# Will this change to a Trainium2 kernel pass its check?

The kernel runs 3 model parts in a row (loftr, citri, dsdec) on the 8 cores of one Trainium2 chip. It is written with Tile and Bass and kept as a source tree under src/, which a build step joins into one file. The check builds it, runs it in the instruction-level simulator with the race detector on, and compares the outputs with a reference. The source before the change passes.

## The change

~~~diff
--- a/src/citri/conv.py
+++ b/src/citri/conv.py
@@ -2,8 +2,8 @@
 from src.common.ops import OP, spread
 from src.common.gemm import product
 BANKS = (0, 1, 7)
-def diagonals(k, n, blocks):
-    k.nc.gpsimd.wait_ge(k.act, n.act)
+def diagonals(k, n, act, blocks):
+    k.nc.gpsimd.wait_ge(k.act, act)
     for b in blocks:
         taps = k.a.vc2[:, 0:88].rearrange("p (j b) -> p j b", b=8)[:, :, b]
         k.nc.gpsimd.affine_select(out=k.a.diag[:, b], in_=spread(taps, 2, 128), compare_op=OP.is_equal, fill=0.0, base=0,
--- a/src/citri/load.py
+++ b/src/citri/load.py
@@ -11,8 +11,7 @@
     consts.rows(k.nc.sync, k.small.citri, k.a.vr2b, [k.ins["citri_" + v] for v in ("g_a0", "b_a0", "b_up0", "b_down0", "b_sq0", "b_ex0", "ls0")])
 def taps(k, n):
     k.nc.tensor.wait_ge(k.small.taps, 16)
-    k.nc.tensor.wait_ge(k.dve, n.dve)
-    return consts.turn(k, n, k.a.vr2, 88, 7, k.a.vc2[:, 0:88])
+    return consts.turn(k, n, k.a.vr2, 88, 0, k.a.vc2[:, 0:88])
 def columns(k, n, bank):
     k.nc.tensor.wait_ge(k.small.citri, 112)
     n = consts.turn(k, n, k.a.vr2b, 49, bank, k.a.vc2[:, 88:137])
--- a/src/common/kernel.py
+++ b/src/common/kernel.py
@@ -5,7 +5,7 @@
 Counts = namedtuple("Counts", "pe act dve pool")
 START = Counts(0, 0, 0, 0)
 RING = 8
-SMALL = "gains taps citri dsdec edge x0 x1 loftr keys values latent bdown"
+SMALL = "gains taps citri dsdec edge x0 x1 loftr keys values queries latent bdown"
 SECTIONS = "state dense pair gate attend project mlp final"
 MARKS = "begun keep0 keep1 norm3 state gate kvs qs mixs os hid3 pair y0 y0r y1r h3 parts rows1 y1 out0 out1 out2 out3"
 ROWS = "y0 y1 fs"
--- a/src/loftr/load.py
+++ b/src/loftr/load.py
@@ -1,7 +1,7 @@
 import concourse.bass as bass
 from src.citri import load as citri
 from src.common import consts, stream
-from src.loftr.plan import WQ
+from src.loftr.plan import WO
 def weights(k, *names):
     tiles = dict(w_k=k.a.wk, w_v=k.a.wv, w_q=k.a.wq, w_o=k.a.wo, w_mup=k.a.wmup, w_mdown=k.a.wmdown)
     return [(tiles[name][:], k.ins["loftr_" + name].rearrange("(b p) c -> p b c", p=128), ()) for name in names]
@@ -18,7 +18,7 @@
     consts.edges(k, sp, pid)
     consts.rows(sp, k.small.loftr, a.vr1b, [ins["loftr_" + v] for v in ("g_m", "b_m", "b_mup", "b_mdown")])
     sp.wait_ge(k.small.values, 32)
-    stream.run(k, WQ, weights(k, "w_q"))
+    stream.run(k, WO, weights(k, "w_o"))
     consts.rows(act, k.small.gains, a.vr1, [ins["loftr_g_a"], ins["loftr_b_a"]])
     act.preload_act_table_set("natural_log_exp_and_others")
     act.wait_ge(k.dve, 2)
@@ -28,7 +28,10 @@
     bias(act, k.small.loftr, 2, "b_q")
     bias(act, k.small.loftr, 3, "b_o")
     citri.vectors(k)
+def queries(k):
+    ((out, src, _),) = weights(k, "w_q")
+    k.nc.scalar.dma_start(out=out, in_=src).then_inc(k.small.queries, 16)
 def columns(k, n):
     k.nc.tensor.wait_ge(k.small.loftr, 96)
-    return consts.turn(k, n, k.a.vr1b, 20, 3, k.a.vc1[:, 8:28])
+    return consts.turn(k, n, k.a.vr1b, 20, 7, k.a.vc1[:, 8:28])
 
--- a/src/loftr/oproj.py
+++ b/src/loftr/oproj.py
@@ -13,11 +13,11 @@
         ins = add(k, b, a.brow[:, 3, c], a.e0[:])
     ins.then_inc(k.pe, 1)
     return n._replace(pe=n.pe + 1)
-def run(k, n):
+def run(k, n, dve):
     nc, a = k.nc, k.a
     stream.wait(nc.tensor, k, WO)
     for h in range(2):
-        nc.tensor.wait_ge(k.dve, n.dve - 1 + h)
+        nc.tensor.wait_ge(k.dve, dve - 1 + h)
         for b in range(4):
             for i in (2 * h, 2 * h + 1):
                 ins = add(k, b, a.wo[:, i, b * 128:b * 128 + 128], a.mixT[:, i, :], stop=i == 3)
--- a/src/loftr/plan.py
+++ b/src/loftr/plan.py
@@ -1,8 +1,8 @@
-WQ, WO, WMUP, WMDOWN = 0, 1, 3, 8
+WO, WMUP, WMDOWN = 1, 3, 8
 STATE = (
-    "ident ones5 ones10 ones11 e0 eps edge x vr1 vr1b brow vc1 xh st1 mv1 rs1 hT neg ek kk vv qT sn sd wk wv wq vr2 vr2b "
+    "ident ones5 ones10 ones11 e0 eps edge x vr1 brow vc1 xh st1 mv1 rs1 hT neg ek kk vv qT sn sd wk wv wq wo vr2 vr2b vr1b "
 )
 DENSE = (
-    "ident eps edge vr2 vr2b gl lat0 lat1 lat2 lat3 latT0 latT1 latT2 wuk wq3 sall sn sd qT neg mixT brow wo x1b ones5 mu1 c1 c1q rs2 h2 gb1 vc1 wmup hid1 wmdown y0c y0o "
+    "ident eps e0 x edge vr1b vr2 vr2b gl lat0 lat1 lat2 lat3 latT0 latT1 latT2 wuk wq3 sall sn sd qT neg mixT brow wo x1b ones5 mu1 c1 c1q rs2 h2 gb1 vc1 wmup hid1 wmdown y0c y0o "
 )
 
--- a/src/loftr/query.py
+++ b/src/loftr/query.py
@@ -1,12 +1,10 @@
-from src.common import stream
 from src.common.ops import AF, OP
 from src.loftr.config import NP, SMALL
-from src.loftr.plan import WQ
 from src.common.gemm import block, product
 QUERIES = (4, 7)
 def project(k, n):
     nc, a = k.nc, k.a
-    stream.wait(nc.tensor, k, WQ)
+    nc.tensor.wait_ge(k.small.queries, 16)
     nc.tensor.wait_ge(k.small.loftr, 96)
     for h in range(2):
         for b in (2 * h, 2 * h + 1):
--- a/src/schedule.py
+++ b/src/schedule.py
@@ -28,6 +28,7 @@
         n = r = norm.rows(k, n, 0, s.act)
         consts.warm(k, 3, 24)
         n, ready = norm.blocks(k, n, 0, r.pe, g.act)
+        load.queries(k)
         n = s = norm.stats(k, n, 1)
         n = p = kv.first(k, n, 0, ready)
         n = u = norm.rows(k, n, 1, s.act)
@@ -49,8 +50,6 @@
         kv.state(k, f, 0, k.mark.state)
         n = kv.state(k, n, 1, k.mark.state)
         n = query.project(k, n)
-        n = load.columns(k, n)
-        n = oproj.begin(k, n)
         n = consts.means(k, n)
         close(k, n, "state")
     return n
@@ -63,16 +62,18 @@
 def second(k, n):
     a = k.a
     with section(k, "dense", "4567", plan1.DENSE + plan2.DENSE, ("begun", 1, "h3 y0r"), ("norm3", 1, "wup", "0123")):
-        k.nc.sync.wait_ge(k.dve, n.dve)
-        n = mlp.bias(k, n)
-        wo, up, rest = load.weights(k, "w_o", "w_mup", "w_mdown")
-        stream.run(k, plan1.WO, [wo, load3.cache(k, 0), *stream.pieces(up), load3.cache(k, 1), *stream.pieces(rest)])
-        n = load2.taps(k, n)
-        n = conv.diagonals(k, n, range(8))
-        n = down.begin(k, n)
+        k.nc.sync.wait_ge(k.dve, n.dve - 3)
+        up, rest = load.weights(k, "w_mup", "w_mdown")
+        stream.run(k, plan3.LAT[0], [load3.cache(k, 0), *stream.pieces(up), load3.cache(k, 1), *stream.pieces(rest)])
         n = state.total(k, n)
         n = query.mix(k, n)
-        n = o = oproj.run(k, n)
+        m = n
+        n = oproj.begin(k, n)
+        n = load.columns(k, load2.taps(k, n))
+        n = conv.diagonals(k, n, n.act - 1, range(8))
+        n = down.begin(k, n)
+        n = o = oproj.run(k, n, m.dve)
+        n = mlp.bias(k, n)
         late = []
         def more(n):
             late.extend((n.pe, ((0, 7, n.act - 1, 0),)))
~~~

## Review

The change moves the w_o load, the query load, the loftr columns and several waits. Which order of steps does src/schedule.py set in the state and dense sections before the change?

~~~text
$ cat -n src/schedule.py | sed -n '1,80p'
1	from src.citri import conv, down, gate, pair, up
2	from src.citri import load as load2
3	from src.citri import norm as norm2
4	from src.citri import out as out2
5	from src.citri import plan as plan2
6	from src.common import consts, rows, stream
7	from src.common.kernel import START
8	from src.common.sections import close, section, solo
9	from src.dsdec import cache, context, final, latent, scores, vectors, weights
10	from src.dsdec import down as down3
11	from src.dsdec import load as load3
12	from src.dsdec import mlp as mlp3
13	from src.dsdec import oproj as oproj3
14	from src.dsdec import plan as plan3
15	from src.dsdec import query as query3
16	from src.loftr import kv, load, mlp, norm, oproj, out, query, state
17	from src.loftr import plan as plan1
18	def first(k):
19	    with section(k, "state", "01234567", plan1.STATE, ("state", 4, "ssend")):
20	        load.start(k)
21	        n = consts.fixed(k, START)
22	        n = kv.counts(k, state.blank(k, n))
23	        k.nc.tensor.wait_ge(k.dve, 1)
24	        consts.warm(k, 3, 38)
25	        n = g = norm.gains(k, n)
26	        consts.warm(k, 3, 8)
27	        n = s = norm.stats(k, n, 0)
28	        n = r = norm.rows(k, n, 0, s.act)
29	        consts.warm(k, 3, 24)
30	        n, ready = norm.blocks(k, n, 0, r.pe, g.act)
31	        n = s = norm.stats(k, n, 1)
32	        n = p = kv.first(k, n, 0, ready)
33	        n = u = norm.rows(k, n, 1, s.act)
34	        n = m = kv.low(k, n, 0, p.pe)
35	        n, ready = norm.blocks(k, n, 1, u.pe, g.act)
36	        n = e = kv.power(k, n, 0, m.dve)
37	        k.nc.tensor.wait_ge(k.pool, 3)
38	        n = p = kv.second(k, n, 0, ready)
39	        n = m = kv.low(k, n, 1, p.pe)
40	        n = kv.keys(k, n, 0, e.act)
41	        n = p = kv.first(k, n, 1)
42	        n = e = kv.power(k, n, 1, m.dve)
43	        n = kv.values(k, n, 0, p.pe)
44	        n = p = kv.second(k, n, 1)
45	        f = n
46	        n = kv.keys(k, n, 1, e.act)
47	        n = kv.values(k, n, 1, p.pe)
48	        consts.warm(k, 5, 4)
49	        kv.state(k, f, 0, k.mark.state)
50	        n = kv.state(k, n, 1, k.mark.state)
51	        n = query.project(k, n)
52	        n = load.columns(k, n)
53	        n = oproj.begin(k, n)
54	        n = consts.means(k, n)
55	        close(k, n, "state")
56	    return n
57	def between(k, b, bank):
58	    before = []
59	    def wait(n):
60	        before.append(n.pe)
61	        return cache.turned(k, n, b, (bank,))
62	    return wait, lambda n: cache.copied(k, n, b, (bank,), before[0], alone=True)
63	def second(k, n):
64	    a = k.a
65	    with section(k, "dense", "4567", plan1.DENSE + plan2.DENSE, ("begun", 1, "h3 y0r"), ("norm3", 1, "wup", "0123")):
66	        k.nc.sync.wait_ge(k.dve, n.dve)
67	        n = mlp.bias(k, n)
68	        wo, up, rest = load.weights(k, "w_o", "w_mup", "w_mdown")
69	        stream.run(k, plan1.WO, [wo, load3.cache(k, 0), *stream.pieces(up), load3.cache(k, 1), *stream.pieces(rest)])
70	        n = load2.taps(k, n)
71	        n = conv.diagonals(k, n, range(8))
72	        n = down.begin(k, n)
73	        n = state.total(k, n)
74	        n = query.mix(k, n)
75	        n = o = oproj.run(k, n)
76	        late = []
77	        def more(n):
78	            late.extend((n.pe, ((0, 7, n.act - 1, 0),)))
79	            return cache.turned(k, n, 1, late[1])
80	        n = mlp.norm(k, n, *between(k, 0, (3, 4, 0, 0)), more)
~~~

The old order put load.columns and oproj.begin in the state section after query.project, and the dense section began with mlp.bias, the w_o stream, taps and diagonals. How does src/loftr/load.py queue its loads, and on which engine?

~~~text
$ cat -n src/loftr/load.py | sed -n '1,40p'
1	import concourse.bass as bass
2	from src.citri import load as citri
3	from src.common import consts, stream
4	from src.loftr.plan import WQ
5	def weights(k, *names):
6	    tiles = dict(w_k=k.a.wk, w_v=k.a.wv, w_q=k.a.wq, w_o=k.a.wo, w_mup=k.a.wmup, w_mdown=k.a.wmdown)
7	    return [(tiles[name][:], k.ins["loftr_" + name].rearrange("(b p) c -> p b c", p=128), ()) for name in names]
8	def start(k):
9	    a, ins, sp, act = k.a, k.ins, k.nc.sync, k.nc.scalar
10	    x, pid = ins["loftr_x"], sp.partition_id()
11	    def bias(engine, sem, i, name):
12	        engine.dma_start(out=a.brow[0:1, i, :], in_=ins["loftr_" + name].rearrange("(o c) -> o c", o=1)).then_inc(sem, 16)
13	    for at, tile, first, n in ((pid * 116 + 90, 0, 0, 128), ((pid * 12 + 90) % 96, 1, 0, 6), (pid * 12, 1, 6, 18), (pid * 32 + 1024, 1, 24, 32)):
14	        sp.dma_start(out=a.x[first:first + n, tile, :], in_=x[bass.ds(at, n), :]).then_inc((k.small.x0, k.small.x1)[tile], 16)
15	    (wk, wk_in, _), (wv, wv_in, _) = weights(k, "w_k", "w_v")
16	    sp.dma_start(out=wk, in_=wk_in).then_inc(k.small.keys, 16)
17	    sp.dma_start(out=wv, in_=wv_in).then_inc(k.small.values, 16)
18	    consts.edges(k, sp, pid)
19	    consts.rows(sp, k.small.loftr, a.vr1b, [ins["loftr_" + v] for v in ("g_m", "b_m", "b_mup", "b_mdown")])
20	    sp.wait_ge(k.small.values, 32)
21	    stream.run(k, WQ, weights(k, "w_q"))
22	    consts.rows(act, k.small.gains, a.vr1, [ins["loftr_g_a"], ins["loftr_b_a"]])
23	    act.preload_act_table_set("natural_log_exp_and_others")
24	    act.wait_ge(k.dve, 2)
25	    bias(act, k.small.keys, 0, "b_k")
26	    bias(act, k.small.values, 1, "b_v")
27	    consts.rows(act, k.small.taps, a.vr2, [ins["citri_taps0"]])
28	    bias(act, k.small.loftr, 2, "b_q")
29	    bias(act, k.small.loftr, 3, "b_o")
30	    citri.vectors(k)
31	def columns(k, n):
32	    k.nc.tensor.wait_ge(k.small.loftr, 96)
33	    return consts.turn(k, n, k.a.vr1b, 20, 3, k.a.vc1[:, 8:28])
~~~

src/schedule.py line 69 streams w_o with plan1.WO, and the change replaces that with plan3.LAT[0]. What do the lines of src/common/stream.py hold about numbering, semaphores and waits?

~~~text
$ grep -rnE '.*' src/common/stream.py
1:from src.common.kernel import RING
2:def run(k, first, loads):
3:    sp = k.nc.sync
4:    for i, (out, src, credits) in enumerate(loads, first):
5:        if i >= RING:
6:            sp.wait_ge(k.ring[i % RING], 16 * (i // RING))
7:        for sem, value in credits:
8:            sp.wait_ge(sem, value)
9:        sp.dma_start(out=out, in_=src).then_inc(k.ring[i % RING], 16)
10:PIECES = 4
11:def pieces(load):
12:    out, src, credits = load
13:    m = out.shape[1] // PIECES
14:    return [(out[:, i * m:i * m + m], src[:, i * m:i * m + m], () if i else credits) for i in range(PIECES)]
15:def landed(k, i):
16:    return k.ring[i % RING], 16 * (i // RING + 1)
17:def wait(engine, k, i, count=1):
18:    for j in range(count):
19:        engine.wait_ge(*landed(k, i + j))
20:def release(k):
21:    k.tc.no_sync_barrier()
22:    k.nc.gpsimd.nop().then_inc(k.go, 1)
23:    k.tc.no_sync_barrier()
24:def behind(k, i):
25:    k.nc.sync.wait_ge(k.go, i)
~~~

In src/common/stream.py, line 6 waits for 16 * (i // RING) on ring[i % RING] before a load of index i at or above RING, and line 9 increments that slot. The change drops the ring index 0 of WQ and starts the dense stream at plan3.LAT[0], a value not yet read. Which indices does src/dsdec/plan.py set for its loads?

~~~text
$ grep -rnE '.*' src/dsdec/plan.py
1:LAT, WUK, WQ, ROT, WUV, WO, WGATE, WUP, WDOWN = (2, 7, 14, 15, 24, 25), 18, 19, 26, 27, 31, 32, 36, 40
2:GATE = (
3:    "ident eps e2r sq sqb vc2 gl wex wuk x3f x3 x3q r3 r3c ones10 wq3 wkv qn qr turn wukT rot rotT lat4 lat5 latT4 latT5 wuv0 wdown hid2 precv yT y0o y1T "
4:)
5:ATTEND = (
6:    "ones5 ident eps qall qpad kvall latn lsq newg lrs vc3 krt turn latT0 latT1 latT2 latT3 latT4 latT5 rotT newT P smx sown snew dg PT whose pn PTn lat0 lat1 lat2 lat3 lat4 lat5 ctxT wuv0 wuv1 wuv2 "
7:    "wuv3 wo3 wgate wupg fall "
8:)
9:PROJECT = (
10:    "ones5 wo3 mixall "
11:)
12:MLP = (
13:    "ones5 oall x3 xn xnq vc3 xg2 ones11 eps r4 wgate wupg wdown3 gt ut tt "
14:)
15:FINAL = (
16:    "ones5 hidall wdown3 fall fs xn y2T ident "
17:)
~~~

Line 1 of src/dsdec/plan.py gives LAT[0] as 2, so the dense stream would run from 2 to 11 and index 8 would wait on ring slot 0 for 16, with index 0 gone. Which lines over src/ touch ring slots by any spelling?

~~~text
$ grep -rnE '\.ring\b|\bring\[|"ring|RING|stream\.run|import .*\brun\b|getattr' src
src/schedule.py:69:        stream.run(k, plan1.WO, [wo, load3.cache(k, 0), *stream.pieces(up), load3.cache(k, 1), *stream.pieces(rest)])
src/schedule.py:86:        stream.run(k, plan2.WUP, [*load2.up(k), *(load3.cache(k, b) for b in range(2, 4))])
src/schedule.py:87:        stream.run(k, plan2.WDOWN, load2.second(k, o.pe))
src/schedule.py:88:        stream.run(k, plan3.WUK, [load3.keys(k), *load3.queries(k)])
src/schedule.py:128:        stream.run(k, plan2.WEX, [load2.excite(k)])
src/schedule.py:144:        stream.run(k, plan3.LAT[4], load3.third(k))
src/schedule.py:165:        stream.run(k, plan3.WUV + 1, load3.fourth(k))
src/schedule.py:238:        stream.run(k, plan3.WDOWN, load3.sixth(k))
src/common/arena.py:98:        self.lat, self.latT, self.wuv = ([getattr(self, f"{name}{b}") for b in range(count)] for name, count in (("lat", 6), ("latT", 6), ("wuv", 4)))
src/common/arena.py:99:        self.y2r = [getattr(self, f"y2r{q}") for q in range(4)]
src/common/arena.py:102:        return [getattr(self, n)[:] for n in names.split()] + [self.bank[int(b)][:] for b in banks]
src/common/sections.py:3:    done = {(getattr(k.fin, name), CLOSERS): k.a.pick(names, banks)} | {(getattr(k.mark, m), value): k.a.pick(*what) for m, value, *what in ready}
src/common/sections.py:6:    return k.tc.tile_critical(name=mark, done={(getattr(k.mark, mark), 1): list(tensors)})
src/common/sections.py:10:        engine.nop().then_inc(getattr(k.fin, name), 1)
src/common/stream.py:1:from src.common.kernel import RING
src/common/stream.py:5:        if i >= RING:
src/common/stream.py:6:            sp.wait_ge(k.ring[i % RING], 16 * (i // RING))
src/common/stream.py:9:        sp.dma_start(out=out, in_=src).then_inc(k.ring[i % RING], 16)
src/common/stream.py:16:    return k.ring[i % RING], 16 * (i // RING + 1)
src/common/kernel.py:7:RING = 8
src/common/kernel.py:19:        self.ring = [tc.alloc_semaphore(f"ring{i}") for i in range(RING)]
src/loftr/load.py:21:    stream.run(k, WQ, weights(k, "w_q"))
src/build.py:6:module's names by string (globals(), getattr on a module), assignments to another module's names.
src/build.py:52:            if ours and (n not in self.tree.body or getattr(n, "level", 0)):
src/build.py:85:        at = f"{path_of(self.name)}:{getattr(n, 'lineno', 0)}"
src/build.py:116:            outer = [*a.defaults, *filter(None, a.kw_defaults), *getattr(n, "decorator_list", ())]
src/build.py:117:            outer += [x for x in (*(y.annotation for y in args), getattr(n, "returns", None)) if x]
src/dsdec/final.py:24:        copy(a.y2r[q][:], a.bf(q)[0:48, 0:512]).then_inc(getattr(k.mark, f"out{q}"), 1)
~~~

The list of stream.run calls decides whether slot 0 has another increment, and the same output shows the ring spellings. Indices of later streams may be congruent to 0 modulo 8 and so touch slot 0. Which values does src/citri/plan.py give to WUP, WDOWN, WSQ and WEX?

~~~text
$ grep -rnE '.*' src/citri/plan.py
1:WUP, WDOWN, WSQ, WEX = 12, 16, 17, 23
2:DENSE = (
3:    "ones10 vc2 diag wdown wsq vr3 vc3 csb cs turn ub mu2 c2 c2q rs3 pat qs qpad whose "
4:)
5:PAIR = (
6:    "brow pat y0o gb2 h3 h3p hid2 vc2 wup wdown wsq ysb wgate latT3 vc3 wq3 wkv wex "
7:)
~~~

The taps helper calls consts.turn with a bank argument and a count. Which PSUM bank and semaphore waits does turn use in src/common/consts.py?

~~~text
$ cat -n src/common/consts.py | sed -n '37,48p'
37	def rows(engine, sem, tile, vectors):
38	    at = 0
39	    for v in vectors:
40	        flat = v.rearrange("(r c) -> r c", c=128) if len(v.shape) == 1 else v.rearrange("j (b c) -> (j b) c", c=128)
41	        engine.dma_start(out=tile[at:at + flat.shape[0], :], in_=flat).then_inc(sem, 16)
42	        at += flat.shape[0]
43	def turn(k, n, rows, count, bank, out):
44	    nc, a = k.nc, k.a
45	    transposes.turn(k, bank, ((rows[0:count, :], 0),)).then_inc(k.pe, 1)
46	    nc.scalar.wait_ge(k.pe, n.pe + 1)
47	    nc.scalar.activation(out=out, in_=a.bf(bank)[:, 0:count], func=AF.Copy).then_inc(k.act, 1)
48	    return n._replace(pe=n.pe + 1, act=n.act + 1)
~~~

Before the change, the taps, diagonals, down.begin, total and mix steps come between oproj.begin and oproj.run. Which banks and counts does src/loftr/query.py use?

~~~text
$ cat -n src/loftr/query.py | sed -n '1,60p'
1	from src.common import stream
2	from src.common.ops import AF, OP
3	from src.loftr.config import NP, SMALL
4	from src.loftr.plan import WQ
5	from src.common.gemm import block, product
6	QUERIES = (4, 7)
7	def project(k, n):
8	    nc, a = k.nc, k.a
9	    stream.wait(nc.tensor, k, WQ)
10	    nc.tensor.wait_ge(k.small.loftr, 96)
11	    for h in range(2):
12	        for b in (2 * h, 2 * h + 1):
13	            out = a.f32(QUERIES[h])[:, (b % 2) * NP:(b % 2) * NP + NP]
14	            ins = product(k, out, [(block(a.brow, 2, b), a.e0[:])] + [(block(a.wq, i, b), a.hT[:, i, 0:NP]) for i in range(4)])
15	        ins.then_inc(k.pe, 1)
16	    for h in range(2):
17	        nc.vector.wait_ge(k.pe, n.pe + h + 1)
18	        nc.vector.tensor_scalar(a.neg[:, h, 0:2 * NP], a.f32(QUERIES[h])[:, 0:2 * NP], 0.0, None, OP.min).then_inc(k.dve, 1)
19	    for h in range(2):
20	        ek = a.ek[:, h, 0:2 * NP]
21	        nc.scalar.wait_ge(k.dve, n.dve + h + 1)
22	        nc.scalar.activation(out=ek, in_=a.neg[:, h, 0:2 * NP], func=AF.Exp).then_inc(k.act, 1)
23	        nc.vector.wait_ge(k.act, n.act + h + 1)
24	        out = a.qT[:, 2 * h:2 * h + 2, :].rearrange("p b c -> p (b c)")
25	        nc.vector.scalar_tensor_tensor(out, a.f32(QUERIES[h])[:, 0:2 * NP], 0.0, ek, OP.max, OP.add).then_inc(k.dve, 1)
26	    return n._replace(pe=n.pe + 2, act=n.act + 2, dve=n.dve + 4)
27	def mix(k, n):
28	    nc, a = k.nc, k.a
29	    for h in range(2):
30	        for i, (w, bank) in enumerate(((a.sd, 3), (a.sn, 1))):
31	            if h == 0:
32	                nc.tensor.wait_ge(k.act, n.act - 1 + i)
33	                nc.tensor.wait_ge(k.dve, n.dve - 1 + i)
34	            for g in (2 * h, 2 * h + 1):
35	                ins = nc.tensor.matmul(a.f32(bank + h)[:, (g % 2) * NP:(g % 2) * NP + NP], w[:, g, :], a.qT[:, g, :], start=True, stop=True)
36	            ins.then_inc(k.pe, 1)
37	        den = a.neg[:, h, 0:2 * NP]
38	        nc.scalar.wait_ge(k.pe, n.pe + 2 * h + 1)
39	        nc.scalar.activation(out=den, in_=a.f32(3 + h)[:, 0:2 * NP], func=AF.Ln, scale=SMALL, bias=a.eps[:, 2:3]).then_inc(k.act, 1)
40	        nc.scalar.wait_ge(k.act, n.act + 2 * h + 1)
41	        nc.scalar.activation(out=den, in_=den, func=AF.Exp, scale=-1.0, bias=a.eps[:, 3:4]).then_inc(k.act, 1)
42	        nc.vector.wait_ge(k.pe, n.pe + 2 * h + 2)
43	        nc.vector.wait_ge(k.act, n.act + 2 * h + 2)
44	        nc.vector.tensor_tensor(a.mixT[:, 2 * h:2 * h + 2, :].rearrange("p b c -> p (b c)"), a.f32(1 + h)[:, 0:2 * NP], den, OP.mult).then_inc(k.dve, 1)
45	    return n._replace(pe=n.pe + 4, act=n.act + 4, dve=n.dve + 2)
~~~

The dense section calls state.total before query.mix. Which waits and banks do the lines of src/loftr/state.py contain?

~~~text
$ grep -rnE '.*' src/loftr/state.py
1:from src.common import exchange
2:from src.common.ops import AF
3:from src.common.gemm import product
4:def blank(k, n):
5:    k.nc.gpsimd.memset(k.a.sn[:], 0.0).then_inc(k.pool, 1)
6:    k.nc.gpsimd.memset(k.a.sd[:], 0.0).then_inc(k.pool, 1)
7:    return n._replace(pool=n.pool + 2)
8:def gather(k):
9:    exchange.broadcast(k.tc, (k.a.sall[:], k.a.ssend[:].rearrange("p g c -> p (g c)"), exchange.GATHER))
10:def total(k, n):
11:    nc, a = k.nc, k.a
12:    out = a.f32(0)[:, 0:260]
13:    product(k, out, ((a.ident[:], a.sall[:, r, :]) for r in range(8))).then_inc(k.pe, 1)
14:    p = out.rearrange("p (g c) -> p g c", g=4)
15:    nc.scalar.wait_ge(k.pe, n.pe + 1)
16:    nc.vector.wait_ge(k.pe, n.pe + 1)
17:    nc.scalar.activation(out=a.sd[0:64, :, 0:64], in_=p[0:64, :, 64:65].broadcast_to([64, 4, 64]), func=AF.Copy).then_inc(k.act, 1)
18:    nc.vector.tensor_copy(a.sd[64:128, :, 64:128], p[64:128, :, 0:1].broadcast_to([64, 4, 64])).then_inc(k.dve, 1)
19:    nc.scalar.activation(out=a.sn[0:64, :, 0:64], in_=p[0:64, :, 0:64], func=AF.Copy).then_inc(k.act, 1)
20:    nc.vector.tensor_copy(a.sn[64:128, :, 64:128], p[64:128, :, 1:65]).then_inc(k.dve, 1)
21:    return n._replace(pe=n.pe + 1, act=n.act + 2, dve=n.dve + 2)
~~~

Taps reuse bank 0 after state.total, and src/loftr/query.py lines 32 and 33 wait for total's scalar and vector counts. Back to index 8, which is WMDOWN: which engine waits for it in src/loftr/mlp.py?

~~~text
$ cat -n src/loftr/mlp.py | sed -n '1,60p'
1	from src.common import consts, norms, stream
2	from src.common.ops import AF, OP
3	from src.loftr.config import NP, VEC
4	from src.loftr.plan import WMDOWN, WMUP
5	from src.common.gemm import block, product
6	def norm(k, n, wait, filled, more):
7	    nc, a = k.nc, k.a
8	    half = [a.f32(5 + h)[:, 0:2 * NP].rearrange("p (b c) -> p b c", b=2) for h in range(2)]
9	    nc.vector.wait_ge(k.pe, n.pe - 1)
10	    nc.vector.tensor_copy(a.x1b[:, 0:2, :], half[0]).then_inc(k.dve, 1)
11	    nc.scalar.wait_ge(k.pe, n.pe)
12	    nc.scalar.copy(a.x1b[:, 2:4, :], half[1]).then_inc(k.act, 1)
13	    n = n._replace(act=n.act + 1, dve=n.dve + 1)
14	    consts.warm(k, 1, 6)
15	    nc.tensor.wait_ge(k.act, n.act)
16	    nc.tensor.wait_ge(k.dve, n.dve)
17	    n = norms.mean(k, n, a.ones5[:], 7, NP, [a.x1b[:, b, :] for b in range(4)], a.mu1[:])
18	    n = wait(n)
19	    n = norms.center(k, n, [(half[h], a.c1[:, 2 * h:2 * h + 2, :], a.mu1[:], 2) for h in range(2)],
20	                     [(a.c1[:, 2 * h:2 * h + 2, :], a.c1q[:, 2 * h:2 * h + 2, :], h + 1) for h in range(2)])
21	    n = filled(n)
22	    n = norms.deviation(k, n, a.ones5[:], 0, NP, [(a.c1q[:, b, :], n.act - 1 + b // 2) for b in range(4)], a.eps[:, 0:1], a.rs2[:])
23	    n = more(n)
24	    return norms.scale(k, n, n.act, a.c1, a.rs2[:], a.h2, NP, a.vc1, [VEC["g_m"] + b for b in range(4)])
25	def bias(k, n):
26	    k.nc.vector.wait_ge(k.act, n.act)
27	    k.nc.vector.tensor_copy(k.a.h2[:, :, NP:NP + 1], k.a.vc1[:, VEC["b_m"]:VEC["b_m"] + 4].unsqueeze(2)).then_inc(k.dve, 1)
28	    return n._replace(dve=n.dve + 1)
29	def up(k, n):
30	    nc, a = k.nc, k.a
31	    stream.wait(nc.tensor, k, WMUP, stream.PIECES)
32	    for o in range(8):
33	        out = a.f32(1 + o % 4)
34	        if o >= 4:
35	            nc.tensor.wait_ge(k.act, n.act + o - 3)
36	        product(k, out[:, 0:NP + 1], ((block(a.wmup, i, o), a.h2[:, i, :], *[(k.dve, n.dve - 3 + i)] * (o == 0)) for i in range(4))).then_inc(k.pe, 1)
37	        at = VEC["b_mup"] + o
38	        nc.vector.wait_ge(k.pe, n.pe + o + 1)
39	        nc.vector.tensor_tensor(a.gb1[:, o:o + 1], out[:, NP:NP + 1], a.vc1[:, at:at + 1], OP.add).then_inc(k.dve, 1)
40	        nc.scalar.wait_ge(k.dve, n.dve + o + 1)
41	        nc.scalar.activation(out=a.hid1[:, o, :], in_=out[:, 0:NP], func=AF.Gelu_apprx_tanh, bias=a.gb1[:, o:o + 1]).then_inc(k.act, 1)
42	    return n._replace(pe=n.pe + 8, act=n.act + 8, dve=n.dve + 8)
43	def down(k, n):
44	    nc, a = k.nc, k.a
45	    stream.wait(nc.tensor, k, WMDOWN, stream.PIECES)
46	    nc.scalar.preload_act_table_set("natural_log_exp_and_others")
47	    for o in range(4):
48	        at = (o % 2) * NP
49	        out = a.f32(5 + o // 2)[:, at:at + NP]
50	        ins = product(k, out, ((block(a.wmdown, i, o), a.hid1[:, i, :], *[(k.act, n.act - 7 + i)] * (o == 0)) for i in range(8)), start=False, shared=True)
51	        if o % 2:
52	            ins.then_inc(k.pe, 1)
53	    for o in range(4):
54	        src = a.f32(5 + o // 2)[:, (o % 2) * NP:(o % 2) * NP + NP]
55	        bias = a.vc1[:, VEC["b_mdown"] + o:VEC["b_mdown"] + o + 1]
56	        (nc.vector, nc.scalar)[o // 2].wait_ge(k.pe, n.pe + o // 2 + 1)
57	        if o < 2:
58	            nc.vector.tensor_scalar(a.y0c[:, o, :], src, bias, None, OP.add).then_inc(k.dve, 1)
59	        else:
60	            nc.scalar.activation(out=a.y0c[:, o, :], in_=src, func=AF.Identity, bias=bias).then_inc(k.act, 1)
~~~

Line 45 of src/loftr/mlp.py makes nc.tensor wait for WMDOWN, index 8, so slot 0 at 32. The earlier list shows one then_inc on ring slots, src/common/stream.py line 9. What follows oproj.run in src/schedule.py, and which streams stand behind index 8 on sync?

~~~text
$ cat -n src/schedule.py | sed -n '76,130p'
76	        late = []
77	        def more(n):
78	            late.extend((n.pe, ((0, 7, n.act - 1, 0),)))
79	            return cache.turned(k, n, 1, late[1])
80	        n = mlp.norm(k, n, *between(k, 0, (3, 4, 0, 0)), more)
81	        n = mlp.up(k, n)
82	        n = cache.copied(k, n, 1, late[1], late[0], alone=True)
83	        vectors.vectors(k)
84	        n = vectors.turn(k, n)
85	        n = mlp.down(k, n)
86	        stream.run(k, plan2.WUP, [*load2.up(k), *(load3.cache(k, b) for b in range(2, 4))])
87	        stream.run(k, plan2.WDOWN, load2.second(k, o.pe))
88	        stream.run(k, plan3.WUK, [load3.keys(k), *load3.queries(k)])
89	        down.bias(k)
90	        n, ready = conv.edges(k, n)
91	        n = load2.columns(k, vectors.columns(k, n, 2), 3)
92	        n = conv.run(k, n, ready)
93	        c = n.pe
94	        n = norm2.bias(k, vectors.blank(k, n))
95	        k.nc.gpsimd.nop().then_inc(k.mark.begun, 1)
96	        pe, one, two = [], ((4, 6, n.act + 5, 0),), []
97	        def fill(i, n):
98	            pe.append(n.pe)
99	            if i == 0:
100	                return out.copy(k, out.turn(k, n), n.pe + 2, (0,))
101	            if i == 1:
102	                return cache.turned(k, n, 2, one)
103	            if i == 2:
104	                n = cache.copied(k, n, 2, one, pe[1], alone=True)
105	                two.append((7, 4, 0, n.dve))
106	                return n
107	            k.nc.scalar.wait_ge(k.act, n.act)
108	            k.nc.scalar.nop().then_inc(k.mark.norm3, 1)
109	            k.nc.scalar.preload_act_table_set("gelu_apprx_tanh_and_others")
110	            return out.copy(k, cache.turned(k, n, 3, two), pe[0] + 2, (1, 2))
111	        n = norm2.run(k, n, c, fill)
112	        k.nc.vector.wait_ge(k.dve, n.dve)
113	        k.nc.vector.nop().then_inc(k.mark.h3, 1)
114	        k.nc.scalar.wait_ge(k.act, n.act)
115	        k.nc.scalar.nop().then_inc(k.mark.y0r, 1)
116	        close(k, n, "dense")
117	    k.tc.no_sync_barrier()
118	    return n, pe[3], two
119	def half(k, n, pe, two):
120	    with section(k, "pair", "01237", plan2.PAIR, ("gate", 3, "e2s psend", "45")):
121	        n = vectors.pad(k, n, k.a.wgate)
122	        dve = n.dve
123	        n = cache.copied(k, n, 3, two, pe)
124	        n = up.run(k, n, True, dve)
125	        n = vectors.gains(k, n, k.a.wq3, 0, 384, *(stream.landed(k, plan3.WQ + i) for i in range(stream.PIECES)))
126	        before = n.act
127	        stream.behind(k, 1)
128	        stream.run(k, plan2.WEX, [load2.excite(k)])
129	        load3.latent(k)
130	        n = up.run(k, n, False, free=[before - 3 + b for b in range(4)], between=down.rows(k, n, before))
~~~

The later streams of src/schedule.py lines 86 to 88 stand behind index 8 on sync. What does the check return?

## Verdict

1. The change removes WQ, ring index 0, and loads w_q from the scalar queue with small.queries. w_o keeps index 1. The dense stream starts at LAT[0] = 2: cache 2, w_mup 3 to 6, cache 7, w_mdown 8 to 11.
2. src/common/stream.py line 6 makes sync wait, before index 8, for ring[0] >= 16 * (8 // 8) = 16. Before, the w_q load of index 0 met this through line 9. The grep over src/ shows that line as the one increment of ring slots, and no stream.run now has index 0. Sync stops before w_mdown.
3. src/loftr/mlp.py line 45 makes tensor wait for index 8, ring[0] at 32, which never comes. The later streams of schedule.py lines 86 to 88 stand behind on sync.
4. Bank 0 for taps: query.py lines 32 and 33 make tensor wait for both scalar and vector readers of state.total; closed.
5. Bank 7 for columns: its vector readers in query.project precede state.total's vector copies, which tensor awaits; closed.
6. Diagonals wait for n.act - 1, the taps copy, since columns adds one; oproj.run's m.dve equals mix's count; closed.
7. Heaviest risk: step 2, a stop.

Forecast: deadlock.

## The check

~~~text
tile_stack_loftr_citri_dsdec.py: 49 modules, 1743 lines
E   concourse.bass_interp.DeadlockException: Deadlock detected!
Core 0 deadlocked waiting for Sem105 (ring0), sem=0 is_ge 16 in I-573
Core 0 deadlocked waiting for Sem105 (ring0), sem=0 is_ge 32 in I-863
Core 0 deadlocked waiting for Sem103 (at_dve), sem=54 is_ge 59 in I-937
Core 0 deadlocked waiting for Sem117 (small_dsdec), sem=0 is_ge 112 in I-854
Core 0 deadlocked waiting for Sem101 (at_pe), sem=37 is_ge 39 in I-910
(cores stuck: [0, 1, 2, 3, 4, 5, 6, 7]; every core's waits and its program are in check.log)
1 failed
~~~

## Finding the cause

The check returned a deadlock on ring0 at 0, with waits for 16 and for 32. A cure may count the w_q load in slot 0 again. What text does queries in src/loftr/load.py now hold?

~~~text
$ cat -n src/loftr/load.py | sed -n '17,37p'
17	    sp.dma_start(out=wv, in_=wv_in).then_inc(k.small.values, 16)
18	    consts.edges(k, sp, pid)
19	    consts.rows(sp, k.small.loftr, a.vr1b, [ins["loftr_" + v] for v in ("g_m", "b_m", "b_mup", "b_mdown")])
20	    sp.wait_ge(k.small.values, 32)
21	    stream.run(k, WO, weights(k, "w_o"))
22	    consts.rows(act, k.small.gains, a.vr1, [ins["loftr_g_a"], ins["loftr_b_a"]])
23	    act.preload_act_table_set("natural_log_exp_and_others")
24	    act.wait_ge(k.dve, 2)
25	    bias(act, k.small.keys, 0, "b_k")
26	    bias(act, k.small.values, 1, "b_v")
27	    consts.rows(act, k.small.taps, a.vr2, [ins["citri_taps0"]])
28	    bias(act, k.small.loftr, 2, "b_q")
29	    bias(act, k.small.loftr, 3, "b_o")
30	    citri.vectors(k)
31	def queries(k):
32	    ((out, src, _),) = weights(k, "w_q")
33	    k.nc.scalar.dma_start(out=out, in_=src).then_inc(k.small.queries, 16)
34	def columns(k, n):
35	    k.nc.tensor.wait_ge(k.small.loftr, 96)
36	    return consts.turn(k, n, k.a.vr1b, 20, 7, k.a.vc1[:, 8:28])
~~~

Counting w_q in slot 0 leaves small.queries without an increment, so each of its readers matters. Which lines of the changed src/ name queries, and does any besides the load and the query projection use small.queries?

~~~text
$ grep -rnE 'queries|QUERIES' src
src/schedule.py:31:        load.queries(k)
src/schedule.py:89:        stream.run(k, plan3.WUK, [load3.keys(k), *load3.queries(k)])
src/common/kernel.py:8:SMALL = "gains taps citri dsdec edge x0 x1 loftr keys values queries latent bdown"
src/loftr/query.py:4:QUERIES = (4, 7)
src/loftr/query.py:7:    nc.tensor.wait_ge(k.small.queries, 16)
src/loftr/query.py:11:            out = a.f32(QUERIES[h])[:, (b % 2) * NP:(b % 2) * NP + NP]
src/loftr/query.py:16:        nc.vector.tensor_scalar(a.neg[:, h, 0:2 * NP], a.f32(QUERIES[h])[:, 0:2 * NP], 0.0, None, OP.min).then_inc(k.dve, 1)
src/loftr/query.py:23:        nc.vector.scalar_tensor_tensor(out, a.f32(QUERIES[h])[:, 0:2 * NP], 0.0, ek, OP.max, OP.add).then_inc(k.dve, 1)
src/loftr/load.py:31:def queries(k):
src/loftr/load.py:33:    k.nc.scalar.dma_start(out=out, in_=src).then_inc(k.small.queries, 16)
src/dsdec/load.py:12:def queries(k):
~~~

In the dense section, oproj.begin now writes banks 5 and 6. Which values do KEYS and VALUES have in src/loftr?

~~~text
$ grep -rnE 'KEYS|VALUES' src/loftr
src/loftr/kv.py:4:KEYS, VALUES = (2, 3), (6, 7)
src/loftr/kv.py:11:    product(k, a.f32((KEYS, VALUES)[i][0]), pieces).then_inc(k.pe, 1)
src/loftr/kv.py:17:            out, cols = a.f32((KEYS, VALUES)[i][1])[SPLIT * h:SPLIT * h + SPLIT, 0:256], slice(256 * h, 256 * h + 256)
src/loftr/kv.py:30:    k.nc.vector.tensor_scalar(k.a.neg[:, t, 0:WIDTH[t]], k.a.f32(KEYS[t])[:, 0:WIDTH[t]], 0.0, None, OP.min).then_inc(k.dve, 1)
src/loftr/kv.py:39:    k.nc.vector.scalar_tensor_tensor(k.a.kk[:, t, w], k.a.f32(KEYS[t])[:, w], 0.0, k.a.ek[:, t, w], OP.max, OP.add).then_inc(k.dve, 1)
src/loftr/kv.py:43:    v = a.f32(VALUES[t])[:, 0:WIDTH[t]].rearrange("p (g c) -> p g c", g=groups)
~~~

With w_q counted and awaited in slot 0, the sync engine's wait at n.dve - 3 would order query.project's tensor wait on that slot before the load of index 8. Does the changed src/schedule.py still have that wait and order as the diff shows?

~~~text
$ cat -n src/schedule.py | sed -n '46,78p'
46	        f = n
47	        n = kv.keys(k, n, 1, e.act)
48	        n = kv.values(k, n, 1, p.pe)
49	        consts.warm(k, 5, 4)
50	        kv.state(k, f, 0, k.mark.state)
51	        n = kv.state(k, n, 1, k.mark.state)
52	        n = query.project(k, n)
53	        n = consts.means(k, n)
54	        close(k, n, "state")
55	    return n
56	def between(k, b, bank):
57	    before = []
58	    def wait(n):
59	        before.append(n.pe)
60	        return cache.turned(k, n, b, (bank,))
61	    return wait, lambda n: cache.copied(k, n, b, (bank,), before[0], alone=True)
62	def second(k, n):
63	    a = k.a
64	    with section(k, "dense", "4567", plan1.DENSE + plan2.DENSE, ("begun", 1, "h3 y0r"), ("norm3", 1, "wup", "0123")):
65	        k.nc.sync.wait_ge(k.dve, n.dve - 3)
66	        up, rest = load.weights(k, "w_mup", "w_mdown")
67	        stream.run(k, plan3.LAT[0], [load3.cache(k, 0), *stream.pieces(up), load3.cache(k, 1), *stream.pieces(rest)])
68	        n = state.total(k, n)
69	        n = query.mix(k, n)
70	        m = n
71	        n = oproj.begin(k, n)
72	        n = load.columns(k, load2.taps(k, n))
73	        n = conv.diagonals(k, n, n.act - 1, range(8))
74	        n = down.begin(k, n)
75	        n = o = oproj.run(k, n, m.dve)
76	        n = mlp.bias(k, n)
77	        late = []
78	        def more(n):
~~~

The message named ring0 and at_dve, at_pe and small_dsdec besides. Which lines of check.log tell the instructions of the stuck waits?

~~~text
$ grep -rnE 'I-573\b|I-863\b|I-937\b|I-854\b|I-910\b' check.log
18: Core 0 deadlocked waiting for Sem105 (ring0), sem=0 is_ge 16 in instruction I-573
19: Core 0 deadlocked waiting for Sem105 (ring0), sem=0 is_ge 32 in instruction I-863
20: Core 0 deadlocked waiting for Sem103 (at_dve), sem=54 is_ge 59 in instruction I-937
21: Core 0 deadlocked waiting for Sem117 (small_dsdec), sem=0 is_ge 112 in instruction I-854
22: Core 0 deadlocked waiting for Sem101 (at_pe), sem=37 is_ge 39 in instruction I-910
794: Core 5 deadlocked waiting for Sem105 (ring0), sem=0 is_ge 16 in instruction I-573
795: Core 5 deadlocked waiting for Sem105 (ring0), sem=0 is_ge 32 in instruction I-863
796: Core 5 deadlocked waiting for Sem103 (at_dve), sem=54 is_ge 59 in instruction I-937
797: Core 5 deadlocked waiting for Sem117 (small_dsdec), sem=0 is_ge 112 in instruction I-854
798: Core 5 deadlocked waiting for Sem101 (at_pe), sem=37 is_ge 39 in instruction I-910
858: Core 3 deadlocked waiting for Sem105 (ring0), sem=0 is_ge 16 in instruction I-573
859: Core 3 deadlocked waiting for Sem105 (ring0), sem=0 is_ge 32 in instruction I-863
860: Core 3 deadlocked waiting for Sem103 (at_dve), sem=54 is_ge 59 in instruction I-937
861: Core 3 deadlocked waiting for Sem117 (small_dsdec), sem=0 is_ge 112 in instruction I-854
862: Core 3 deadlocked waiting for Sem101 (at_pe), sem=37 is_ge 39 in instruction I-910
1572: Core 7 deadlocked waiting for Sem105 (ring0), sem=0 is_ge 16 in instruction I-573
1573: Core 7 deadlocked waiting for Sem105 (ring0), sem=0 is_ge 32 in instruction I-863
1574: Core 7 deadlocked waiting for Sem103 (at_dve), sem=54 is_ge 59 in instruction I-937
1575: Core 7 deadlocked waiting for Sem117 (small_dsdec), sem=0 is_ge 112 in instruction I-854
1576: Core 7 deadlocked waiting for Sem101 (at_pe), sem=37 is_ge 39 in instruction I-910
(80 lines in all)
~~~

Sync holds the w_mdown copy for ring0 at 16, and tensor waits for ring0 at 32. KEYS and VALUES are (2, 3) and (6, 7). Does counting the w_q load in ring slot 0 again let the stream go on and the check pass?

The message names ring0 at 0 with waits for 16 (sync, I-573, the w_mdown copy) and 32 (tensor, I-863). src/common/stream.py line 6 holds index 8, the first w_mdown piece, until ring[0] reaches 16 * (8 // 8) = 16. The old w_q load had index 0 and gave that 16 through line 9. The change removed stream.run(k, WQ, ...) and made src/loftr/load.py line 33 increment small.queries, so slot 0 has no first increment. Sync stops there, w_mdown never arrives, and tensor stops at the WMDOWN wait of src/loftr/mlp.py line 45; the waits on at_dve, at_pe and small_dsdec likely follow from that.

~~~diff
--- a/src/common/kernel.py
+++ b/src/common/kernel.py
@@ -5,7 +5,7 @@
 Counts = namedtuple("Counts", "pe act dve pool")
 START = Counts(0, 0, 0, 0)
 RING = 8
-SMALL = "gains taps citri dsdec edge x0 x1 loftr keys values queries latent bdown"
+SMALL = "gains taps citri dsdec edge x0 x1 loftr keys values latent bdown"
 SECTIONS = "state dense pair gate attend project mlp final"
 MARKS = "begun keep0 keep1 norm3 state gate kvs qs mixs os hid3 pair y0 y0r y1r h3 parts rows1 y1 out0 out1 out2 out3"
 ROWS = "y0 y1 fs"
--- a/src/loftr/load.py
+++ b/src/loftr/load.py
@@ -30,7 +30,7 @@
     citri.vectors(k)
 def queries(k):
     ((out, src, _),) = weights(k, "w_q")
-    k.nc.scalar.dma_start(out=out, in_=src).then_inc(k.small.queries, 16)
+    k.nc.scalar.dma_start(out=out, in_=src).then_inc(k.ring[0], 16)
 def columns(k, n):
     k.nc.tensor.wait_ge(k.small.loftr, 96)
     return consts.turn(k, n, k.a.vr1b, 20, 7, k.a.vc1[:, 8:28])
--- a/src/loftr/query.py
+++ b/src/loftr/query.py
@@ -4,7 +4,7 @@
 QUERIES = (4, 7)
 def project(k, n):
     nc, a = k.nc, k.a
-    nc.tensor.wait_ge(k.small.queries, 16)
+    nc.tensor.wait_ge(k.ring[0], 16)
     nc.tensor.wait_ge(k.small.loftr, 96)
     for h in range(2):
         for b in (2 * h, 2 * h + 1):
~~~

The w_q load on the scalar queue brings ring0 to 16, index 8 is then issued and brings it to 32, and the tensor wait is met. The sync wait at n.dve - 3 stays behind the tensor wait on slot 0. The check likely passes on all 8 cores.

~~~text
tile_stack_loftr_citri_dsdec.py: 49 modules, 1743 lines
Relative error of output 0 in the simulator: 2.717e-03
Relative error of output 1 in the simulator: 4.004e-03
Relative error of output 2 in the simulator: 4.572e-03
1 passed
~~~

The fix was run again with one part left out at a time (lines of the changed kernel):
- src/common/kernel.py:8: not needed, the check passes without it.
- src/loftr/load.py:33: needed; without it: E   concourse.bass_interp.DeadlockException: Deadlock detected!
- src/loftr/query.py:7: needed; without it: E   concourse.bass_interp.DeadlockException: Deadlock detected!

What is left of the fix, which passes:

~~~diff
--- a/src/loftr/load.py
+++ b/src/loftr/load.py
@@ -30,7 +30,7 @@
     citri.vectors(k)
 def queries(k):
     ((out, src, _),) = weights(k, "w_q")
-    k.nc.scalar.dma_start(out=out, in_=src).then_inc(k.small.queries, 16)
+    k.nc.scalar.dma_start(out=out, in_=src).then_inc(k.ring[0], 16)
 def columns(k, n):
     k.nc.tensor.wait_ge(k.small.loftr, 96)
     return consts.turn(k, n, k.a.vr1b, 20, 7, k.a.vc1[:, 8:28])
--- a/src/loftr/query.py
+++ b/src/loftr/query.py
@@ -4,7 +4,7 @@
 QUERIES = (4, 7)
 def project(k, n):
     nc, a = k.nc, k.a
-    nc.tensor.wait_ge(k.small.queries, 16)
+    nc.tensor.wait_ge(k.ring[0], 16)
     nc.tensor.wait_ge(k.small.loftr, 96)
     for h in range(2):
         for b in (2 * h, 2 * h + 1):
~~~

## Why

In src/common/stream.py, line 6 makes sync wait before index 8, the first w_mdown piece, until ring[0] reaches 16. The old w_q load had index 0 and supplied that 16 through line 9. The change moved w_q to the scalar queue, counted it in small.queries and left index 0 unused. The run ended in a deadlock: ring0 stood at 0, with sync waiting for 16 (I-573) and tensor for 32 (I-863). With the w_q load incrementing ring[0] and src/loftr/query.py waiting on that slot, the check passed. With either edit left out, query.py waited on a semaphore that the w_q load did not increment, and the check deadlocked.

Read before the verdict: src/schedule.py:1-80, src/loftr/load.py:1-40, src/common/consts.py:37-48, src/loftr/query.py:1-60, src/loftr/mlp.py:1-60, src/schedule.py:76-130.
